# Will this change to a Trainium2 kernel pass its check?

The kernel runs 3 model parts in a row (tinyllama, hgrn, minicpm2) on the 8 cores of one Trainium2 chip. It is written with Tile and Bass and kept as a source tree under src/, which a build step joins into one file. The check builds it, runs it in the instruction-level simulator with the race detector on, and compares the outputs with a reference. The source before the change passes.

## The change

~~~diff
--- a/src/common/consts.py
+++ b/src/common/consts.py
@@ -9,7 +9,8 @@
     ("warm", 1024, FIRST, LAST),
     ("turn", 256, FIRST, "attn"),
     ("mask", 256, FIRST, "attn"),
-    ("landing", 8192, "up2", LAST, 2),
+    ("landingy0A", 8192, "up2", "qkv3"), ("landingy0B", 8192, "up2", "qkv3"),
+    ("landingy1A", 8192, "tail", LAST), ("landingy1B", 8192, "tail", LAST), ("landingy2", 6144, "tail", LAST),
     ("vec_rows", 256, FIRST, "qkv"),
     ("vec", 34 * 4, FIRST, LAST),
     ("tiny", 64, FIRST, LAST, 48),
@@ -42,8 +43,4 @@
     t = cx.tile("mask", [128, 128], BF16)
     nc.gpsimd.memset(t[:], 0.0)
     nc.gpsimd.affine_select(out=t[:], in_=t[:], compare_op=ALU.is_ge, fill=MASKED, base=0, pattern=[[-1, 128]], channel_multiplier=1)
-def landings(cx):
-    cx.live["landings"] = [cx.tile("landing", [128, 4096], BF16) for _ in range(2)]
-    for t in cx["landings"]:
-        cx.nc.gpsimd.memset(t[:], 0.0)
 
--- a/src/common/exchange.py
+++ b/src/common/exchange.py
@@ -3,69 +3,67 @@
 from src.common.ctx import F32
 GROUPS = [list(range(8))]
 ARMS = 256
-RING = 48
-LOOSE = 2
+SLOTS = 64
 ROWS = "R p f -> S p R f"
-TO_RANK0 = "rank0"
 class Exchange:
-    def __init__(self, cx, order):
-        self.cx, self.order, self.at, self.unread = cx, order, -1, {}
+    def __init__(self, cx, groups):
+        self.cx, self.groups, self.at, self.todo, self.unread = cx, groups, -1, [], {}
         self._open_next()
     def _open_next(self):
         self.at += 1
-        if self.at == len(self.order):
+        if self.at == len(self.groups):
             return
-        cx, (name, stream, tiles) = self.cx, self.order[self.at]
-        self._settle(stream)
-        if stream == TO_RANK0:
-            cx["landings"].reverse()
-            landing = [cx["landings"][0][:]]
-        else:
-            landing = [cx.tile(buffer, shape, dtype, chunk)[:] for buffer, chunk, shape, dtype in tiles]
-        slots = RING if self.at == 0 else 4 if len(tiles) > 1 else 2
-        self.opening = cx.tc.collective(replica_groups=GROUPS, shared_outs=landing, sems=slots, stream=stream, alternate_barrier_sems=stream == TO_RANK0)
+        cx, group = self.cx, self.groups[self.at]
+        self.todo = [name for name, _ in group]
+        self._settle()
+        landing = [cx.tile(buffer, shape, dtype, chunk)[:] for _, tiles in group for buffer, chunk, shape, dtype in tiles]
+        slots = SLOTS if self.at == 0 else 2 * len(landing)
+        self.opening = cx.tc.collective(replica_groups=GROUPS, shared_outs=landing, sems=slots, stream=f"group{self.at % 2}")
         self.cc = self.opening.__enter__()
         self.free = list(self.cc.sems)
-    def _close(self):
-        self.opening.__exit__(None, None, None)
-        self._open_next()
-    def _settle(self, stream):
-        old = list(self.unread)[:-LOOSE] if len(self.unread) > LOOSE else []
-        for key in [*old, *(k for k in self.unread if k[0] == stream)]:
-            if key in self.unread:
-                cc, slot, count, sources = self.unread.pop(key)
-                cc.wait_inc(slot, count, acquire_for_writing=sources, block_collective=True)
+        for name in self.todo:
+            if "landing" + name in cx.live:
+                cx.nc.vector.memset(cx["landing" + name][:], 0.0)
+    def _sent(self, name):
+        assert self.todo.pop(0) == name, name
+        if not self.todo:
+            self.opening.__exit__(None, None, None)
+            self._open_next()
+    def _settle(self, loose=2):
+        for key in list(self.unread)[: max(len(self.unread) - loose, 0)]:
+            cc, slot, count, sources = self.unread.pop(key)
+            cc.wait_inc(slot, count, acquire_for_writing=sources, block_collective=True)
     def finish(self):
-        for key in list(self.unread):
-            self._settle(key[0])
+        self._settle(0)
     def send(self, name, parts, form="repeat", last=True):
-        assert self.order[self.at][0] == name, (self.order[self.at], name)
+        assert self.todo[0] == name, (self.todo, name)
+        self._settle(6)
         cc, arrived, read = self.cc, self.free.pop(), self.free.pop()
         total = 0
         for dst, src, pattern in parts:
             total += cc.remote_dma_broadcast_einops(dst, src, remote_sem=arrived, local_sem=read, **{form: pattern})
         cc.wait_inc(arrived, total, acquire=[dst for dst, _, _ in parts])
         count = len(parts) * self.cx.nc.gpsimd.remote_dma_broadcast_local_sem_inc
-        self.unread[self.order[self.at][1], name, last] = (cc, read, count, [src for _, src, _ in parts])
+        self.unread[name, last] = (cc, read, count, [src for _, src, _ in parts])
         if last:
-            self._close()
+            self._sent(name)
     def send_192(self, name, full, half, sent_full, sent_half):
         self.send(name, [(full, sent_full, ROWS), (half[0:64, 1:9], sent_half, ROWS), (half[64:128, 0:8], sent_half, ROWS)])
     def send_words(self, name, dst, src):
         self.send(name, [(dst[:].bitcast(F32), src[:].bitcast(F32), ROWS)])
     def send_to_rank0(self, name, shape, src):
-        assert self.order[self.at][0] == name, (self.order[self.at], name)
-        cx, cc = self.cx, self.cc
+        assert self.todo[0] == name, (self.todo, name)
+        cx, cc, arrived = self.cx, self.cc, self.free.pop()
         rows, width = shape
-        dst = cx["landings"][0][:rows, : 8 * width].rearrange("p (r f) -> p r f", r=8)
+        dst = cx["landing" + name][:rows, : 8 * width].rearrange("p (r f) -> p r f", r=8)
         for arm in cx.tc.SwitchCoreId([mybir.EngineType.Pool], n=ARMS):
             rank = arm.logical % 8
             peer = _route(arm, rank, 0)
-            cc.remote_dma(dst[:, rank], src, remote_sem=cc.sems[0], pid=peer.peer_pid, routing_id=peer.peer_routing_id, dma_engine_mask=peer.peer_dma_mask)
+            cc.remote_dma(dst[:, rank], src, remote_sem=arrived, pid=peer.peer_pid, routing_id=peer.peer_routing_id, dma_engine_mask=peer.peer_dma_mask)
             if rank == 0:
                 engines = sum(bin(_route(arm, r, 0).peer_dma_mask).count("1") for r in range(8))
-                cc.wait_inc(cc.sems[0], engines, acquire=[dst])
-        self._close()
+                cc.wait_inc(arrived, engines, acquire=[dst])
+        self._sent(name)
         return dst
 def _route(arm, sender, receiver):
     return get_cc_xor_peer_info(arm.logical - arm.logical % 8 + sender, sender ^ receiver, node_id_4=arm.node_id_4)
--- a/src/hgrn/plan.py
+++ b/src/hgrn/plan.py
@@ -8,9 +8,9 @@
     ("keep", 768, "gatesA", "gatesB", 4), ("leave", 768, "gatesA", "gatesB", 2), ("feed", 768, "gatesA", "gatesB", 4),
     ("lift2", 768, "gatesA", "gatesB", 2), ("side2", 384, "gatesA", "gatesB", 4), ("trail", 768, "gatesA", "gatesB", 4),
     ("z", 384, "gatesA", "tail", 4), ("z_full", 3072, "upB", "proj2B"), ("z_half", 3456, "upB", "proj2B"),
-    ("xn2", 1536, "downB", "proj3", 2), ("xg2", 768, "downB", "qkv3", 2), ("xg2_all", 6144, "gatesA", "proj3", 2),
+    ("xn2", 1536, "downB", "proj3", 2), ("xg2", 768, "downB", "qkv3", 2), ("xg2_allA", 6144, "gatesA", "proj3"), ("xg2_allB", 6144, "up2", "proj3"),
     ("row4", 768, "mid", "proj3", 2), ("hid2", 1536, "mid", "proj3", 3),
-    ("part2", 6144, "up2", "up3", 2), ("recv2", 6144, "gatesB", "proj3", 2),
+    ("part2", 6144, "up2", "up3", 2), ("recv2A", 6144, "up2", "proj3"), ("recv2T", 768, "tail", "proj3"), ("recv2D", 5376, "tail", "proj3"),
     ("y1", 1536, "up2", "fin3"), ("x3", 100, "tail", "mix"), ("x3_all", 832, "tail", "qkv3"),
 ]
 def rows_192(name):
@@ -32,13 +32,11 @@
 def _half(c):
     every = [128, 8, 2 * c.n]
     return {
-        "z": ("z" + c.name, c.name, [("z_full", c.name, [128, 8, c.n], BF16), ("z_half", c.name, [128, 9, c.n], BF16)]),
-        "xg2": ("xg2" + c.name, c.name, [("xg2_all", c.name, every, BF16), ("sums_all", "xg2" + c.name, [8, c.n], F32)]),
-        "y1": ("y1" + c.name, "rank0", []),
+        "z": [("z_full", c.name, [128, 8, c.n], BF16), ("z_half", c.name, [128, 9, c.n], BF16)],
+        "xg2": [("xg2_all", c.name, every, BF16), ("sums_all", "xg2" + c.name, [8, c.n], F32)],
+        "y1": [("landing", "y1" + c.name, [128, 4096], BF16)],
     }
-def _part(c, stream):
-    return ("part2" + c.name, stream, [("recv2", c.name, [128, 8, 2 * c.n], BF16)])
-EXCHANGES = {name + c.name: item for c in (A, B) for name, item in _half(c).items()}
-EXCHANGES |= {"part2A": _part(A, "A"), "part2T": _part(TAIL, "T"), "part2D": _part(BODY, "B")}
-EXCHANGES["x3"] = ("x3", "T", [("x3_all", "", [128, 8, 50], BF16)])
+EXCHANGES = {name + c.name: tiles for c in (A, B) for name, tiles in _half(c).items()}
+EXCHANGES |= {"part2" + c.name: [("recv2", c.name, [128, 8, 2 * c.n], BF16)] for c in (A, TAIL, BODY)}
+EXCHANGES["x3"] = [("x3_all", "", [128, 8, 50], BF16)]
 
--- a/src/minicpm2/plan.py
+++ b/src/minicpm2/plan.py
@@ -9,8 +9,8 @@
     ("qz", 1880, "up2", "scores"), ("own3", 48, "up2", "mix"), ("spread3", 48, "mix", "mix"),
     ("p3", 1284, "scores", "mix"), ("pT3", 720, "mix", "mix"), ("p_new", 144, "up2", "mix"),
     ("m4", 768, "mix", "mix"), ("mA", 48, "mix", "fin3"), ("mB", 48, "mix", "fin3"),
-    ("m_full", 384, "tail", "proj3"), ("m_half", 432, "tail", "proj3"),
-    ("xn3", 192, "proj3", "proj3"), ("sq3", 96, "proj3", "proj3"), ("x4", 100, "proj3", "fin3"), ("x4_all", 832, "qkv3", "fin3"),
+    ("m_full", 384, "tail", "proj3"), ("m_half", 448, "tail", "proj3"),
+    ("xn3", 192, "proj3", "proj3"), ("sq3", 96, "proj3", "proj3"), ("x4", 100, "proj3", "fin3"), ("x4_all", 832, "tail", "fin3"),
     ("h4", KT * 24 * 2, "up3", "up3"), ("side3", 960, "up3", "up3"), ("hid3", 960, "up3", "up3"), ("hidT3", 192, "up3", "up3"),
     ("part3", 768, "up3", "fin3"), ("y2", 768, "fin3", "fin3"),
 ]
@@ -30,12 +30,12 @@
     Load("wq3", "up2", "qkv3", by_ktiles(KT, 320, 12, lambda ins: [(at, ins["minicpm2_w_" + x]) for at, x in ((0, "q"), (192, "k"), (256, "v"))])),
     Load("v_past", "gatesB", "mix", _past("minicpm2_v_past")),
     Load("wp3", "upA", "proj3", rows_192("minicpm2_w_o_own")),
-    Load("wgu3", "qkv3", "up3", by_ktiles(KT, 960, 3, lambda ins: [(0, ins["minicpm2_w_gate"]), (480, ins["minicpm2_w_up"])])),
+    Load("wgu3", "scores", "up3", by_ktiles(KT, 960, 3, lambda ins: [(0, ins["minicpm2_w_gate"]), (480, ins["minicpm2_w_up"])])),
     Load("wd3", "mix", "up3", [([120, 4, 1536], _down)]),
 ]
 EXCHANGES = {
-    "m": ("m", "T", [("m_full", "", [128, 8, SEQS], BF16), ("m_half", "", [128, 9, SEQS], BF16)]),
-    "x4": ("x4", "T", [("x4_all", "", [128, 8, 50], BF16)]),
-    "y2": ("y2", "rank0", []),
+    "m": [("m_full", "", [128, 8, SEQS], BF16), ("m_half", "", [128, 9, SEQS], BF16)],
+    "x4": [("x4_all", "", [128, 8, 50], BF16)],
+    "y2": [("landing", "y2", [128, 8 * 384], BF16)],
 }
 
--- a/src/schedule.py
+++ b/src/schedule.py
@@ -11,9 +11,9 @@
 LOADS = p1.LOADS + p2.LOADS + p3.LOADS
 BUFFERS = consts.BUFFERS + p1.BUFFERS + p2.BUFFERS + p3.BUFFERS + [b for load in LOADS for b in load.buffers()]
 EXCHANGES = p1.EXCHANGES | p2.EXCHANGES | p3.EXCHANGES
-ORDER = (
-    "mixA", "mixB", "xg1A", "xg1B", "part1A", "y0gA", "zA", "xg2A", "part1B", "y0gB", "zB", "part2A", "xg2B",
-    "y0A", "part2T", "y0B", "x3", "m", "part2D", "y1A", "x4", "y1B", "y2",
+GROUPS = (
+    ("mixA", "mixB", "xg1A", "xg1B"), ("part1A",), ("y0gA",), ("zA",), ("xg2A", "part1B"), ("y0gB",), ("zB",),
+    ("part2A", "xg2B", "y0A", "y0B"), ("part2T", "x3", "m", "part2D", "y1A", "x4", "y1B", "y2"),
 )
 ORDERED = {getattr(mybir.EngineType, e) for e in ("PE", "Activation", "DVE", "Pool", "SP")}
 ANY = tuple(range(7))
@@ -37,18 +37,18 @@
     inputs.load(cx)
     inputs.load_small(cx)
     vectors.load(cx)
-    cx.stream.feed("wo1", "wgu1")
-    cx.exchange = Exchange(cx, [EXCHANGES[name] for name in ORDER])
+    cx.stream.feed("wo1", "wgu1", "wd1")
+    cx.exchange = Exchange(cx, [[(name, EXCHANGES[name]) for name in group] for group in GROUPS])
 def tinyllama(cx):
     qkv1.run(cx)
     consts.build(cx)
+    attention.run(cx, {1: lambda: attention.send(cx, A), 2: lambda: attention.send(cx, B)})
     vectors.turn(cx)
     gates.prepare(cx)
-    attention.run(cx, {1: lambda: attention.send(cx, A), 2: lambda: attention.send(cx, B)})
     go(project1.run(cx, A, 0), project1.run(cx, B, 1))
     up, scale = mlp1.up_by_rows(cx, A), mlp1.row(cx, A)
     cx.stream.hold(some(up, 1))
-    cx.stream.feed("wd1", "wg2", "wp2", "k_past", "wd2", "wp3")
+    cx.stream.feed("wg2", "wp2", "k_past", "wd2", "wp3")
     some(up, 6)
     some(scale, 1)
     some(up, 3)
@@ -92,7 +92,6 @@
     cx.stream.hold(some(gated, 1))
     cx.stream.feed("v_past")
     go(gated, scan.run(cx, B))
-    consts.landings(cx)
     qkv3.prepare(cx)
     go(up, mlp2.down(cx, A, ANY))
     projected = project2.run(cx, B, 6)
@@ -103,7 +102,7 @@
     go(projected, turning)
     tail, scale = mlp2.up(cx, TAIL, B, ANY, early=True), mlp2.row(cx, B)
     some(tail, 1)
-    go(scale, finish1.store(cx, A, 6), tail, mlp2.down(cx, TAIL, ANY), finish1.store(cx, B, 5))
+    go(scale, finish1.store(cx, A, 6), finish1.store(cx, B, 5), tail, mlp2.down(cx, TAIL, ANY))
 def minicpm2(cx):
     body = (unit for stage in (mlp2.up(cx, BODY, B, (0, 1, 2)), mlp2.down(cx, BODY, (0, 1, 2))) for unit in stage)
     go(finish2.reduce(cx, A, A, 6))
@@ -111,10 +110,10 @@
     go(finish2.reduce(cx, TAIL, B, 6))
     some(body, 1)
     asking = qkv3.run(cx)
-    cx.stream.hold(some(asking, 1))
-    cx.stream.feed("wgu3")
+    some(asking, 1)
     some(body, 1)
     go(asking)
+    cx.stream.feed("wgu3")
     scored = scores.run(cx)
     some(scored, 1)
     some(body, 1)
--- a/src/tinyllama/attention.py
+++ b/src/tinyllama/attention.py
@@ -1,55 +1,54 @@
-from src.common import matmul, softmax, transpose
+from src.common import softmax, transpose
 from src.common.ctx import BF16, F32
 from src.common.exchange import ROWS
 from src.tinyllama import qkv
 from src.tinyllama.config import HEADS, TT
-LAG_NORM, LAG_FLIP, LAG_MIX = 1, 2, 4
+LAG_FLIP, LAG_MIX = 1, 2
 def run(cx, after):
-    items = [(t, head) for t in range(TT) for head in range(HEADS)]
-    cx.live["mix_banks"] = [None] * (HEADS // 2)
+    items = [(t, pair) for t in range(TT) for pair in range(HEADS // 2)]
+    cx.live["mix_banks"] = [cx.bank([128, 384], F32, (4 + pair,)) for pair in range(HEADS // 2)]
     p, pT = {}, {}
+    qkv.tile(cx, 0)
     for n in range(len(items) + LAG_MIX):
         if n < len(items):
-            t, head = items[n]
-            if n == 0:
-                qkv.tile(cx, 0)
-            p[n] = _weights(cx, t, head)
-            matmul.keep_warm(cx, 512 if t < 2 else 256, 7)
-            if head == 1 and t + 1 < TT:
+            t, pair = items[n]
+            p[n] = _weights(cx, t, pair)
+            if pair == 0 and t + 1 < TT:
                 qkv.tile(cx, t + 1)
-        if 0 <= n - LAG_NORM < len(items):
-            weights, total = p[n - LAG_NORM]
-            softmax.normalise(cx, weights, total)
         if 0 <= n - LAG_FLIP < len(items):
-            pT[n - LAG_FLIP] = _flip(cx, p.pop(n - LAG_FLIP)[0], *items[n - LAG_FLIP])
+            pT[n - LAG_FLIP] = [_flip(cx, weights, total, items[n - LAG_FLIP][0]) for weights, total in p.pop(n - LAG_FLIP)]
         if 0 <= n - LAG_MIX:
-            t, head = items[n - LAG_MIX]
-            _mix(cx, pT.pop(n - LAG_MIX), t, head)
-            if head == HEADS - 1 and t in after:
+            t, pair = items[n - LAG_MIX]
+            _mix(cx, pT.pop(n - LAG_MIX), t, pair)
+            if pair == HEADS // 2 - 1 and t in after:
                 after[t]()
-def _weights(cx, t, head):
-    nc, at, keys = cx.nc, (head % 2) * 64, (t + 1) * 128
-    ps = cx.bank([128, keys], F32, (0, 1, 6))
-    q, k = cx["qT"][at : at + 64, head // 2, t * 128 : keys], cx["kT"][at : at + 64, :keys]
-    nc.tensor.matmul(ps[:], lhsT=q, rhs=k, start=True, stop=False)
-    nc.tensor.matmul(ps[:, t * 128 :], lhsT=cx["ident"][:], rhs=cx["mask"][:], start=False, stop=True)
-    p = cx.tile("p", [128, keys], BF16)
-    return p[:], softmax.exponents(cx, ps[:], p[:])
-def _flip(cx, p, t, head):
+def _weights(cx, t, pair):
+    nc, keys, out = cx.nc, (t + 1) * 128, []
+    banks = [cx.bank([128, keys], F32, (0, 1, 6)) for _ in range(2)]
+    for side, ps in enumerate(banks):
+        at = side * 64
+        q, k = cx["qT"][at : at + 64, pair, t * 128 : keys], cx["kT"][at : at + 64, :keys]
+        nc.tensor.matmul(ps[:], lhsT=q, rhs=k, start=True, stop=False)
+    for ps in banks:
+        nc.tensor.matmul(ps[:, t * 128 :], lhsT=cx["ident"][:], rhs=cx["mask"][:], start=False, stop=True)
+    for ps in banks:
+        p = cx.tile("p", [128, keys], BF16)
+        out.append((p[:], softmax.exponents(cx, ps[:], p[:])))
+    return out
+def _flip(cx, p, total, t):
     nc = cx.nc
+    softmax.normalise(cx, p, total)
     ps = cx.bank([128, t + 1, 128], BF16, (2, 3))
     for j in range(t + 1):
         transpose.to_bank(cx, ps[:, j, :], [(0, p[:, j * 128 : j * 128 + 128])])
     pT = cx.tile("pT", [128, t + 1, 128], BF16)
     nc.scalar.copy(pT[:], ps[:])
     return pT
-def _mix(cx, pT, t, head):
-    if t == 0 and head % 2 == 0:
-        cx["mix_banks"][head // 2] = cx.bank([128, 384], F32, (4 + head // 2,))
-    at = (head % 2) * 64
-    out = cx["mix_banks"][head // 2][at : at + 64, t * 128 : t * 128 + 128]
-    for j in range(t + 1):
-        cx.nc.tensor.matmul(out, lhsT=cx["v"][:, j, :], rhs=pT[:, j, :], start=j == 0, stop=j == t)
+def _mix(cx, both, t, pair):
+    for side, pT in enumerate(both):
+        out = cx["mix_banks"][pair][side * 64 : side * 64 + 64, t * 128 : t * 128 + 128]
+        for j in range(t + 1):
+            cx.nc.tensor.matmul(out, lhsT=cx["v"][:, j, :], rhs=pT[:, j, :], start=j == 0, stop=j == t)
 def send(cx, chunk):
     nc = cx.nc
     mixT = cx.tile("mixT", [128, 2, chunk.n], BF16)
--- a/src/tinyllama/plan.py
+++ b/src/tinyllama/plan.py
@@ -10,9 +10,9 @@
     ("qT", 1536, "qkv", "attn"), ("kT", 768, "qkv", "attn"), ("v", 384, "qkv", "attn"),
     ("p", 768, "attn", "attn", 5), ("pT", 768, "attn", "attn", 6),
     ("mixT", 768, "attn", "upA", 2), ("mix_all", 6144, "in", "proj", 2),
-    ("xn1", 1536, "proj", "mid", 2), ("xg1", 768, "proj", "upB", 2), ("xg1_allA", 6144, "attn", "upA"), ("xg1_allB", 6144, "attn", "upB"),
+    ("xn1", 1536, "proj", "mid", 2), ("xg1", 768, "proj", "upB", 2), ("xg1_allA", 6144, "in", "upA"), ("xg1_allB", 6144, "in", "upB"),
     ("row2", 768, "upA", "upB", 2), ("hid1A", 2304, "upA", "upB"), ("hid1B", 2304, "upA", "downB"),
-    ("part1", 6144, "upA", "gatesB"), ("recv1", 6144, "proj", "mid"),
+    ("part1", 6144, "upA", "gatesB"), ("recv1A", 6144, "proj", "upB"), ("recv1B", 6144, "gatesA", "mid"),
     ("y0", 768, "upB", "tail", 2), ("y0g", 768, "upB", "up2", 2), ("y0g_all", 6144, "upA", "gatesB"),
 ]
 def _p_major(name, chunk):
@@ -33,7 +33,7 @@
     Load("wq", "in", "qkv", [([128, 4, 256], _p_major("tinyllama_w_q", 4)(k)) for k in range(0, KT, 4)]),
     Load("wo1", "in", "proj", by_ktiles(KT, 256, 8, lambda ins: [(0, ins["tinyllama_w_o"])])),
     Load("wgu1", "in", "upB", by_ktiles(KT, 2 * HIDDEN + 64, 2, lambda ins: [(0, ins["tinyllama_w_gate"]), (HIDDEN + 64, ins["tinyllama_w_up"])])),
-    Load("wd1", "upA", "downB", _down + [([128, 1, 2048], _down_last, _pad)]),
+    Load("wd1", "in", "downB", _down + [([128, 1, 2048], _down_last, _pad)]),
 ]
 def join_ends(cx, piece):
     t = cx.stream.arrived["wgu1"][piece]
@@ -41,11 +41,11 @@
 def _half(c):
     every = [128, 8, 2 * c.n]
     return {
-        "mix": ("mix" + c.name, c.name, [("mix_all", c.name, every, BF16)]),
-        "xg1": ("xg1" + c.name, c.name, [("xg1_all", c.name, every, BF16), ("sums_all", "xg1" + c.name, [8, c.n], F32)]),
-        "part1": ("part1" + c.name, c.name, [("recv1", c.name, every, BF16)]),
-        "y0g": ("y0g" + c.name, c.name, [("y0g_all", c.name, every, BF16), ("sums_all", "y0g" + c.name, [8, c.n], F32)]),
-        "y0": ("y0" + c.name, "rank0", []),
+        "mix": [("mix_all", c.name, every, BF16)],
+        "xg1": [("xg1_all", c.name, every, BF16), ("sums_all", "xg1" + c.name, [8, c.n], F32)],
+        "part1": [("recv1", c.name, every, BF16)],
+        "y0g": [("y0g_all", c.name, every, BF16), ("sums_all", "y0g" + c.name, [8, c.n], F32)],
+        "y0": [("landing", "y0" + c.name, [128, 4096], BF16)],
     }
-EXCHANGES = {name + c.name: item for c in (A, B) for name, item in _half(c).items()}
+EXCHANGES = {name + c.name: tiles for c in (A, B) for name, tiles in _half(c).items()}
 
--- a/src/tinyllama/qkv.py
+++ b/src/tinyllama/qkv.py
@@ -1,4 +1,4 @@
-from src.common import matmul, norm, transpose
+from src.common import norm, transpose
 from src.common.ctx import ALU, BF16, F32
 from src.tinyllama import inputs
 from src.tinyllama.config import D, KT, TT
@@ -13,12 +13,12 @@
     for k in range(KT):
         if k == 4:
             inputs.spread(cx)
+        if k == 11:
+            _tables(cx)
         for ps, w in zip(banks, weights):
             nc.tensor.matmul(ps[:], lhsT=w(k), rhs=cx["h1"][:, k, :], start=k == 0, stop=k == KT - 1)
-    matmul.keep_warm(cx, 4096, 0)
     kv, q0, q1 = banks
     raw_kv, raw_q = cx.tile("raw_kv", [128, 384], BF16), cx.tile("raw_q", [128, 2, 384], BF16)
-    _tables(cx)
     nc.scalar.mul(raw_kv[0:64], kv[0:64], 0.125)
     nc.vector.tensor_copy(raw_q[:, 0, :], q0[:])
     nc.scalar.copy(raw_q[:, 1, :], q1[:])
~~~

## Review

The diff replaces the two shared landing tiles in src/common/consts.py by five landing buffers with lifetimes such as "up2" to "qkv3", and moves the calls of vectors.turn and gates.prepare. Which buffers stand in src/common/consts.py, and with what lifetimes?

~~~text
$ cat -n src/common/consts.py | sed -n '1,50p'
1	from src.common.ctx import ALU, BF16, F32
2	from src.common.timeline import FIRST, LAST
3	MASKED = -(2.0**100)
4	BUFFERS = [
5	    ("ident", 256, FIRST, LAST),
6	    ("ident32", 512, FIRST, LAST),
7	    ("ones32", 512, FIRST, LAST),
8	    ("ones", 2, FIRST, LAST),
9	    ("warm", 1024, FIRST, LAST),
10	    ("turn", 256, FIRST, "attn"),
11	    ("mask", 256, FIRST, "attn"),
12	    ("landing", 8192, "up2", LAST, 2),
13	    ("vec_rows", 256, FIRST, "qkv"),
14	    ("vec", 34 * 4, FIRST, LAST),
15	    ("tiny", 64, FIRST, LAST, 48),
16	    ("sums", 768, "proj", "proj3", 3),
17	    ("sums_all", 768, "proj", "tail", 4),
18	    ("pre", 1536, "upA", "proj3", 3),
19	    ("side", 384, "upA", "proj3", 3),
20	    ("lift", 384, "upA", "proj3", 2),
21	    ("sq", 768, "proj", "tail", 2),
22	    ("y_own", 1024, "up2", LAST, 2),
23	]
24	def _diagonal(nc, t, value, base, columns):
25	    nc.gpsimd.affine_select(out=t, in_=t, compare_op=ALU.not_equal, fill=value, base=base, pattern=[[-1, columns]], channel_multiplier=1)
26	def identity(cx, name, dtype):
27	    t = cx.tile(name, [128, 128], dtype)
28	    cx.nc.gpsimd.memset(t[:], 0.0)
29	    _diagonal(cx.nc, t[:], 1.0, 0, 128)
30	def warm(cx):
31	    cx.nc.vector.memset(cx.tile("warm", [128, 512], BF16)[:], 0.0)
32	def build(cx):
33	    nc = cx.nc
34	    nc.vector.memset(cx.tile("ones32", [128, 128], F32)[:], 1.0)
35	    nc.vector.memset(cx.tile("ones", [128, 1], BF16)[:], 1.0)
36	    t = cx.tile("turn", [128, 128], BF16)
37	    nc.gpsimd.memset(t[:], 0.0)
38	    for block in range(4):
39	        up = block % 2 == 0
40	        _diagonal(nc, t[:, block * 32 : block * 32 + 32], -1.0 if up else 1.0, -32 * block + (-32 if up else 32), 32)
41	    nc.vector.memset(cx.tile("ones_row", [1, 192], BF16)[:], 1.0)
42	    t = cx.tile("mask", [128, 128], BF16)
43	    nc.gpsimd.memset(t[:], 0.0)
44	    nc.gpsimd.affine_select(out=t[:], in_=t[:], compare_op=ALU.is_ge, fill=MASKED, base=0, pattern=[[-1, 128]], channel_multiplier=1)
45	def landings(cx):
46	    cx.live["landings"] = [cx.tile("landing", [128, 4096], BF16) for _ in range(2)]
47	    for t in cx["landings"]:
48	        cx.nc.gpsimd.memset(t[:], 0.0)
~~~

The file shows vec_rows living from FIRST to "qkv", and sums_all starting at "proj", which the diff's first group opens earlier, beside mix_all, while vectors.turn moves behind attention.run. From the vectors.turn hunk of src/schedule.py: where does src/common/vectors.py write vec_rows, and does turn read it?

~~~text
$ cat -n src/common/vectors.py | sed -n '1,45p'
1	from concourse import bass
2	from src.common.ctx import BF16, F32
3	ROWS = {
4	    "tinyllama_g_m": 0, "hgrn_g_a": 2, "hgrn_g_m": 4, "hgrn_b_u": 6, "hgrn_b_f": 8, "minicpm2_g_a": 10, "minicpm2_g_m": 22,
5	}
6	COUNT = 34
7	OWNED = ("hgrn_g_a", "hgrn_g_m")
8	def load(cx):
9	    nc = cx.nc
10	    t = cx.tile("vec_rows", [COUNT, 128], BF16)
11	    nc.vector.memset(t[:], 0.0)
12	    for name, row in ROWS.items():
13	        v = cx.ins[name]
14	        v = v[bass.ds((cx.pid % 6) * 256, 256)] if name in OWNED else v[:]
15	        queue = nc.sync if name in OWNED else nc.scalar
16	        full = v.shape[0] // 128
17	        queue.dma_start(out=t[row : row + full, :], in_=v[: full * 128].rearrange("(r c) -> r c", c=128))
18	        if v.shape[0] % 128:
19	            queue.dma_start(out=t[row + full : row + full + 1, : v.shape[0] % 128], in_=v[full * 128 :].rearrange("(r c) -> r c", r=1))
20	    b = cx.tile("bias_o", [1, 256], BF16)
21	    nc.sync.dma_start(out=b[:], in_=cx.ins["hgrn_b_o"][bass.ds((cx.pid % 6) * 256, 256)].unsqueeze(0))
22	def turn(cx):
23	    nc, t = cx.nc, cx["vec_rows"]
24	    ps = cx.bank([128, COUNT], BF16, (7,))
25	    nc.tensor.transpose(ps[:], t[:], cx["ident"][:COUNT, :COUNT])
26	    nc.vector.tensor_copy(cx.tile("vec", [128, COUNT], F32)[:], ps[:])
27	def columns(cx, name, count):
28	    return cx["vec"][:, ROWS[name] : ROWS[name] + count]
29	def column(cx, name, n=0):
30	    at = ROWS[name] + n
31	    return cx["vec"][:, at : at + 1]
~~~

Lines 23 to 26 show that turn transposes vec_rows on nc.tensor and copies to vec, so this read now follows attention.run, beyond the "qkv" end in src/common/consts.py line 13. From the FIRST and LAST import there: where are the buffers placed, where are stage names set, and where is vec_rows used?

~~~text
$ grep -rnE 'FIRST|LAST|BUFFERS|vec_rows|timeline|STAGES|def tile|def bank|\.place|def pack|"attn"|sums_all' src
src/main.py:7:def tile_stack_tinyllama_hgrn_minicpm2_kernel(tc, ins, outs):
src/minicpm2/plan.py:5:BUFFERS = [
src/schedule.py:12:BUFFERS = consts.BUFFERS + p1.BUFFERS + p2.BUFFERS + p3.BUFFERS + [b for load in LOADS for b in load.buffers()]
src/schedule.py:21:    places = arena.solve(BUFFERS)
src/common/ctx.py:8:        self.sbuf, self.psum, self.places = sbuf, psum, places
src/common/ctx.py:11:    def tile(self, name, shape, dtype, chunk=""):
src/common/ctx.py:12:        place = name + chunk if name + chunk in self.places else name
src/common/ctx.py:13:        offset, step, slots = self.places[place]
src/common/ctx.py:25:    def bank(self, shape, dtype, ring):
src/common/arena.py:2:from src.common.timeline import STAGE
src/common/consts.py:2:from src.common.timeline import FIRST, LAST
src/common/consts.py:4:BUFFERS = [
src/common/consts.py:5:    ("ident", 256, FIRST, LAST),
src/common/consts.py:6:    ("ident32", 512, FIRST, LAST),
src/common/consts.py:7:    ("ones32", 512, FIRST, LAST),
src/common/consts.py:8:    ("ones", 2, FIRST, LAST),
src/common/consts.py:9:    ("warm", 1024, FIRST, LAST),
src/common/consts.py:10:    ("turn", 256, FIRST, "attn"),
src/common/consts.py:11:    ("mask", 256, FIRST, "attn"),
src/common/consts.py:12:    ("landing", 8192, "up2", LAST, 2),
src/common/consts.py:13:    ("vec_rows", 256, FIRST, "qkv"),
src/common/consts.py:14:    ("vec", 34 * 4, FIRST, LAST),
src/common/consts.py:15:    ("tiny", 64, FIRST, LAST, 48),
src/common/consts.py:17:    ("sums_all", 768, "proj", "tail", 4),
src/common/consts.py:22:    ("y_own", 1024, "up2", LAST, 2),
src/common/vectors.py:10:    t = cx.tile("vec_rows", [COUNT, 128], BF16)
src/common/vectors.py:23:    nc, t = cx.nc, cx["vec_rows"]
src/common/timeline.py:2:    "in", "qkv", "attn", "proj",
src/common/timeline.py:16:FIRST, LAST = NAMES[0], NAMES[-1]
src/common/residual.py:24:    cx.exchange.send(name + chunk.name, [(cx["sums_all" + name + chunk.name][:], sums[:], "R p f -> S (R p) f")])
src/tinyllama/mlp.py:9:    return norm.gathered_row(cx, cx["sums_allxg1" + chunk.name][:], chunk.groups, D, "row2", (7,), chunk.name)
src/tinyllama/plan.py:5:BUFFERS = [
src/tinyllama/plan.py:8:    ("angles", 768, "in", "qkv", 2), ("turned", 1536, "qkv", "attn", 2), ("row1", 1536, "qkv", "qkv"),
src/tinyllama/plan.py:9:    ("raw_kv", 768, "qkv", "attn"), ("raw_q", 1536, "qkv", "attn"), ("rot", 1024, "attn", "attn", 6),
src/tinyllama/plan.py:10:    ("qT", 1536, "qkv", "attn"), ("kT", 768, "qkv", "attn"), ("v", 384, "qkv", "attn"),
src/tinyllama/plan.py:11:    ("p", 768, "attn", "attn", 5), ("pT", 768, "attn", "attn", 6),
src/tinyllama/plan.py:12:    ("mixT", 768, "attn", "upA", 2), ("mix_all", 6144, "in", "proj", 2),
src/tinyllama/plan.py:13:    ("xn1", 1536, "proj", "mid", 2), ("xg1", 768, "proj", "upB", 2), ("xg1_allA", 6144, "attn", "upA"), ("xg1_allB", 6144, "attn", "upB"),
src/tinyllama/plan.py:45:        "xg1": ("xg1" + c.name, c.name, [("xg1_all", c.name, every, BF16), ("sums_all", "xg1" + c.name, [8, c.n], F32)]),
src/tinyllama/plan.py:47:        "y0g": ("y0g" + c.name, c.name, [("y0g_all", c.name, every, BF16), ("sums_all", "y0g" + c.name, [8, c.n], F32)]),
(45 lines in all)
~~~

Sources of placement are src/common/arena.py, src/common/timeline.py and src/common/ctx.py, and the vec_rows uses printed are vectors.py lines 10 and 23. From those hits: how does arena.solve give offsets by stage, and what does it do with inclusive ends?

~~~text
$ grep -rnE . src/common/arena.py
1:import random
2:from src.common.timeline import STAGE
3:LIMIT = 207 * 1024
4:ALIGN = 32
5:TRIES = 2000
6:def solve(buffers):
7:    rows = []
8:    for name, size, first, last, *slots in buffers:
9:        step, slots = -(-size // ALIGN) * ALIGN, slots[0] if slots else 1
10:        rows.append((step * slots, name, STAGE[first], STAGE[last], step, slots))
11:    assert len({r[1] for r in rows}) == len(rows), "two buffers share a name"
12:    tops = []
13:    for seed in range(TRIES):
14:        shuffle = random.Random(seed)
15:        weight = {r[1]: r[0] * (r[3] - r[2] + 2) * shuffle.uniform(0.4, 1.0) for r in rows}
16:        places, top = _place(sorted(rows, key=lambda r: (-weight[r[1]], r[1])))
17:        if top <= LIMIT:
18:            return places
19:        tops.append(top)
20:    raise AssertionError(f"no room: {min(tops)}; needed by stage {_needed(rows)}")
21:def _place(rows):
22:    placed, places = [], {}
23:    for total, name, first, last, step, slots in rows:
24:        at = 0
25:        for low, high in sorted((o, o + t) for o, t, f, l in placed if f <= last and first <= l):
26:            if at + total <= low:
27:                break
28:            at = max(at, high)
29:        placed.append((at, total, first, last))
30:        places[name] = (at, step, slots)
31:    return places, max(o + t for o, t, _, _ in placed)
32:def _needed(rows):
33:    return {stage: sum(r[0] for r in rows if r[2] <= n <= r[3]) for stage, n in STAGE.items()}
~~~

In the last hits, src/common/ctx.py line 11 defines tile and line 25 defines bank, with places solved ahead. From those hits: does tile return a named SBUF slot, and does bank do likewise for PSUM?

~~~text
$ cat -n src/common/ctx.py | sed -n '1,60p'
1	from concourse import mybir
2	BF16, F32, I32 = mybir.dt.bfloat16, mybir.dt.float32, mybir.dt.int32
3	ALU, ACT = mybir.AluOpType, mybir.ActivationFunctionType
4	BANK = 2048
5	class Ctx:
6	    def __init__(self, tc, ins, outs, sbuf, psum, places):
7	        self.tc, self.nc, self.ins, self.outs = tc, tc.nc, ins, outs
8	        self.sbuf, self.psum, self.places = sbuf, psum, places
9	        self.live, self.turns = {}, {}
10	        self.pid = self.nc.sync.partition_id()
11	    def tile(self, name, shape, dtype, chunk=""):
12	        place = name + chunk if name + chunk in self.places else name
13	        offset, step, slots = self.places[place]
14	        turn = self.turns.get(place, 0)
15	        self.turns[place] = turn + 1
16	        size = 2 if dtype == BF16 else 4
17	        for n in shape[1:]:
18	            size *= n
19	        assert size <= step, f"{name}: {size} bytes in a buffer of {step}"
20	        t = self.sbuf.tile(list(shape), dtype, offset=offset + (turn % slots) * step, name=f"{name}{turn}")
21	        self.live[name + chunk] = t
22	        return t
23	    def __getitem__(self, name):
24	        return self.live[name]
25	    def bank(self, shape, dtype, ring):
26	        turn = self.turns.get(ring, 0)
27	        self.turns[ring] = turn + 1
28	        return self.psum.tile(list(shape), dtype, offset=ring[turn % len(ring)] * BANK, name=f"bank{ring[turn % len(ring)]}")
~~~

Arena lines 25 to 28 let buffers with disjoint stage ranges share bytes, and ctx.py line 20 asks self.sbuf.tile for a fixed offset; tracking is not shown there. From the diff's hunk that moves _tables in src/tinyllama/qkv.py: what does qkv allocate during and after attention, and in which order against the moved turn?

~~~text
$ cat -n src/tinyllama/qkv.py | sed -n '1,78p'
1	from src.common import matmul, norm, transpose
2	from src.common.ctx import ALU, BF16, F32
3	from src.tinyllama import inputs
4	from src.tinyllama.config import D, KT, TT
5	BANKS = (4, 5, 6)
6	def run(cx):
7	    nc = cx.nc
8	    inputs.join_kv(cx)
9	    for t in range(TT):
10	        inputs.turn(cx, t)
11	    banks = [cx.bank([128, 384], F32, (b,)) for b in BANKS]
12	    weights = [lambda k: cx["wkv"][:, k, :], *(lambda k, m=m: cx.stream.ktile("wq", k)[:, m * 128 : m * 128 + 128] for m in range(2))]
13	    for k in range(KT):
14	        if k == 4:
15	            inputs.spread(cx)
16	        for ps, w in zip(banks, weights):
17	            nc.tensor.matmul(ps[:], lhsT=w(k), rhs=cx["h1"][:, k, :], start=k == 0, stop=k == KT - 1)
18	    matmul.keep_warm(cx, 4096, 0)
19	    kv, q0, q1 = banks
20	    raw_kv, raw_q = cx.tile("raw_kv", [128, 384], BF16), cx.tile("raw_q", [128, 2, 384], BF16)
21	    _tables(cx)
22	    nc.scalar.mul(raw_kv[0:64], kv[0:64], 0.125)
23	    nc.vector.tensor_copy(raw_q[:, 0, :], q0[:])
24	    nc.scalar.copy(raw_q[:, 1, :], q1[:])
25	    nc.vector.tensor_copy(raw_kv[64:128], kv[64:128])
26	    cx.tile("qT", [128, 2, 384], BF16), cx.tile("kT", [128, 384], BF16), cx.tile("v", [128, TT, 64], BF16)
27	def _tables(cx):
28	    scale = cx.live["scale1"] = norm.scale_columns(cx, cx["sums1"][:], D)
29	    row = norm.row_broadcast(cx, scale, "row1", (7,))
30	    cx.live["tables"] = [cx.tile("turned", [128, 384], F32) for _ in range(2)]
31	    for ps, out in zip(cx["angle_banks"], cx["tables"]):
32	        cx.nc.vector.tensor_tensor(out=out[:], in0=ps[:], in1=row[:], op=ALU.mult)
33	def tile(cx, t):
34	    nc, tokens = cx.nc, slice(t * 128, t * 128 + 128)
35	    kv, q, qT, kT = cx["raw_kv"], cx["raw_q"], cx["qT"], cx["kT"]
36	    _rotate(cx, kv[0:64, tokens].unsqueeze(1), tokens, kT[0:64, tokens].unsqueeze(1))
37	    nc.scalar.copy(kT[64:128, tokens], kT[0:64, tokens])
38	    _rotate(cx, q[:, :, tokens], tokens, qT[:, :, tokens])
39	    ps = cx.bank([128, 64], BF16, (7,))
40	    transpose.to_bank(cx, ps, [(0, kv[64:128, tokens])])
41	    nc.vector.tensor_scalar(out=cx["v"][:, t, :], in0=ps[:], scalar1=cx["scale1"][:, t : t + 1], scalar2=None, op0=ALU.mult)
42	def _rotate(cx, raw, tokens, out):
43	    nc, (n, m, width) = cx.nc, raw.shape
44	    cos, sin = (x[:n, tokens].unsqueeze(1).to_broadcast([n, m, width]) for x in cx["tables"])
45	    swapped = cx.bank([128, m, width], F32, (7,))
46	    nc.tensor.matmul(swapped[:n], lhsT=cx["turn"][:n, :n], rhs=raw, start=True, stop=True)
47	    straight, crossed = cx.tile("rot", [128, m, width], F32), cx.tile("rot", [128, m, width], F32)
48	    nc.gpsimd.tensor_tensor(out=straight[:n], in0=raw, in1=cos, op=ALU.mult)
49	    nc.vector.tensor_tensor(out=crossed[:n], in0=swapped[:n], in1=sin, op=ALU.mult)
50	    nc.vector.tensor_tensor(out=out, in0=straight[:n], in1=crossed[:n], op=ALU.add)
~~~

Lines 28 to 32 show _tables writing the turned tiles from angle_banks, and line 47 shows rot allocated in every _rotate call, so rot tiles are taken before turn in the changed order. From ctx.py line 20 and the shared bytes: where does the library deal with tiles at overlapping bytes?

~~~text
$ grep -rnE '[Rr]eleased|[Oo]verlap|[Uu]se.after|[Ss]tale|no longer|evict' lib/concourse
(library or docs, not printed)
~~~

The hits in lib/concourse/tile_rust.pyi include a released flag at lines 75 and 101 and an overlap test of intervals at line 941. From the same offset argument of ctx.py line 20: do the docs pages state the rule for overlapping tiles and late readers?

~~~text
$ grep -rnE 'offset=|overlapping tile|same bytes|slot.*(wait|releas|free)|releas.*tile|tile.*releas|dead tile|older tile|later tile|deadlock' docs
(library or docs, not printed)
~~~

Docs page 02-tile.md under docs/trainium-docs/programming-models, at lines 48 to 62, covers hand-placed tiles that overlap, with a first-write wait on earlier tiles. From those lines: what becomes of an older tile's late reader whose bytes a newer tile claimed first?

~~~text
$ cat -n docs/trainium-docs/programming-models/02-tile.md | sed -n '40,92p'
(library or docs, not printed)
~~~

Line 48 says, of tiles placed with offset=, that the first write waits for the last use of tiles written earlier on its bytes. The hazards are the late vec_rows read, sums_all claimed ahead of "proj", and engine order. From ORDERED in the schedule diff: does each engine keep written order, and what runs around the moved calls?

~~~text
$ cat -n src/schedule.py | sed -n '8,62p'
8	from src.tinyllama import plan as p1, inputs, qkv as qkv1, attention, project as project1, mlp as mlp1, finish as finish1
9	from src.hgrn import plan as p2, gates, scan, project as project2, mlp as mlp2, finish as finish2
10	from src.minicpm2 import plan as p3, cache, qkv as qkv3, scores, mix, project as project3, mlp as mlp3, finish as finish3
11	LOADS = p1.LOADS + p2.LOADS + p3.LOADS
12	BUFFERS = consts.BUFFERS + p1.BUFFERS + p2.BUFFERS + p3.BUFFERS + [b for load in LOADS for b in load.buffers()]
13	EXCHANGES = p1.EXCHANGES | p2.EXCHANGES | p3.EXCHANGES
14	ORDER = (
15	    "mixA", "mixB", "xg1A", "xg1B", "part1A", "y0gA", "zA", "xg2A", "part1B", "y0gB", "zB", "part2A", "xg2B",
16	    "y0A", "part2T", "y0B", "x3", "m", "part2D", "y1A", "x4", "y1B", "y2",
17	)
18	ORDERED = {getattr(mybir.EngineType, e) for e in ("PE", "Activation", "DVE", "Pool", "SP")}
19	ANY = tuple(range(7))
20	def run(tc, ins, outs):
21	    places = arena.solve(BUFFERS)
22	    with tc.tile_pool(name="arena", bufs=1) as sbuf, tc.psum_pool(name="banks", bufs=1) as psum:
23	        cx = Ctx(tc, dict(ins), outs, sbuf, psum, places)
24	        owned = bass.ds((cx.pid % 6) * 256, 256)
25	        for name in ("hgrn_w_o", "minicpm2_w_o"):
26	            cx.ins[name + "_own"] = cx.ins[name][:, owned]
27	        cx.stream = Stream(cx, LOADS)
28	        with tc.manual_schedule(engines=ORDERED):
29	            start(cx)
30	            hgrn(cx, tinyllama(cx))
31	            minicpm2(cx)
32	            cx.exchange.finish()
33	def start(cx):
34	    consts.warm(cx)
35	    consts.identity(cx, "ident", BF16)
36	    consts.identity(cx, "ident32", F32)
37	    inputs.load(cx)
38	    inputs.load_small(cx)
39	    vectors.load(cx)
40	    cx.stream.feed("wo1", "wgu1")
41	    cx.exchange = Exchange(cx, [EXCHANGES[name] for name in ORDER])
42	def tinyllama(cx):
43	    qkv1.run(cx)
44	    consts.build(cx)
45	    vectors.turn(cx)
46	    gates.prepare(cx)
47	    attention.run(cx, {1: lambda: attention.send(cx, A), 2: lambda: attention.send(cx, B)})
48	    go(project1.run(cx, A, 0), project1.run(cx, B, 1))
49	    up, scale = mlp1.up_by_rows(cx, A), mlp1.row(cx, A)
50	    cx.stream.hold(some(up, 1))
51	    cx.stream.feed("wd1", "wg2", "wp2", "k_past", "wd2", "wp3")
52	    some(up, 6)
53	    some(scale, 1)
54	    some(up, 3)
55	    go(scale)
56	    some(up, 4)
57	    scale, down = mlp1.row(cx, B), mlp1.down(cx, A, ANY)
58	    some(scale, 1)
59	    go(up)
60	    up = mlp1.up(cx, B, early=True)
61	    some(up, 1)
62	    go(scale)
~~~

Lines 18 and 28 hold PE, Activation, DVE, Pool and SP under manual_schedule, so turn's PE read comes behind attention's PE work, and lines 41 to 43 open the exchange before qkv1.run. From the stage names there: which buffers or loads start at "in", "qkv", "attn" or "proj" and so compete for bytes with vec_rows and sums_all?

~~~text
$ grep -rnE '^ +.*("in", "|"qkv", "|"attn", "|"proj", "|FIRST, ").*|^STAGE|^NAMES|Load\("w' src
src/minicpm2/plan.py:30:    Load("wq3", "up2", "qkv3", by_ktiles(KT, 320, 12, lambda ins: [(at, ins["minicpm2_w_" + x]) for at, x in ((0, "q"), (192, "k"), (256, "v"))])),
src/minicpm2/plan.py:32:    Load("wp3", "upA", "proj3", rows_192("minicpm2_w_o_own")),
src/minicpm2/plan.py:33:    Load("wgu3", "qkv3", "up3", by_ktiles(KT, 960, 3, lambda ins: [(0, ins["minicpm2_w_gate"]), (480, ins["minicpm2_w_up"])])),
src/minicpm2/plan.py:34:    Load("wd3", "mix", "up3", [([120, 4, 1536], _down)]),
src/common/consts.py:10:    ("turn", 256, FIRST, "attn"),
src/common/consts.py:11:    ("mask", 256, FIRST, "attn"),
src/common/consts.py:13:    ("vec_rows", 256, FIRST, "qkv"),
src/common/consts.py:16:    ("sums", 768, "proj", "proj3", 3),
src/common/consts.py:17:    ("sums_all", 768, "proj", "tail", 4),
src/common/consts.py:21:    ("sq", 768, "proj", "tail", 2),
src/common/timeline.py:1:NAMES = (
src/common/timeline.py:2:    "in", "qkv", "attn", "proj",
src/common/timeline.py:15:STAGE = {name: n for n, name in enumerate(NAMES)}
src/tinyllama/plan.py:6:    ("x", 4096, "in", "qkv", 3), ("x_own", 1536, "in", "proj"), ("junk", 4096, "in", "qkv"), ("h1", 12288, "in", "qkv"),
src/tinyllama/plan.py:7:    ("sums1", 12, "in", "qkv"), ("gain1", 32, "in", "qkv"), ("wkv", 4096, "in", "qkv"),
src/tinyllama/plan.py:8:    ("angles", 768, "in", "qkv", 2), ("turned", 1536, "qkv", "attn", 2), ("row1", 1536, "qkv", "qkv"),
src/tinyllama/plan.py:9:    ("raw_kv", 768, "qkv", "attn"), ("raw_q", 1536, "qkv", "attn"), ("rot", 1024, "attn", "attn", 6),
src/tinyllama/plan.py:10:    ("qT", 1536, "qkv", "attn"), ("kT", 768, "qkv", "attn"), ("v", 384, "qkv", "attn"),
src/tinyllama/plan.py:11:    ("p", 768, "attn", "attn", 5), ("pT", 768, "attn", "attn", 6),
src/tinyllama/plan.py:12:    ("mixT", 768, "attn", "upA", 2), ("mix_all", 6144, "in", "proj", 2),
src/tinyllama/plan.py:13:    ("xn1", 1536, "proj", "mid", 2), ("xg1", 768, "proj", "upB", 2), ("xg1_allA", 6144, "attn", "upA"), ("xg1_allB", 6144, "attn", "upB"),
src/tinyllama/plan.py:15:    ("part1", 6144, "upA", "gatesB"), ("recv1", 6144, "proj", "mid"),
src/tinyllama/plan.py:32:    Load("wkv_raw", "in", "qkv", [([128, 2, KT, 64], _kv_piece)]),
src/tinyllama/plan.py:33:    Load("wq", "in", "qkv", [([128, 4, 256], _p_major("tinyllama_w_q", 4)(k)) for k in range(0, KT, 4)]),
src/tinyllama/plan.py:34:    Load("wo1", "in", "proj", by_ktiles(KT, 256, 8, lambda ins: [(0, ins["tinyllama_w_o"])])),
src/tinyllama/plan.py:35:    Load("wgu1", "in", "upB", by_ktiles(KT, 2 * HIDDEN + 64, 2, lambda ins: [(0, ins["tinyllama_w_gate"]), (HIDDEN + 64, ins["tinyllama_w_up"])])),
src/tinyllama/plan.py:36:    Load("wd1", "upA", "downB", _down + [([128, 1, 2048], _down_last, _pad)]),
src/hgrn/plan.py:6:    ("half_bias", 8, "in", "gatesB"), ("bias_o", 512, "in", "proj2B"), ("ones_row", 384, "in", "proj2B"),
src/hgrn/plan.py:24:    Load("wg2", "upA", "gatesB", by_ktiles(KT, 640, 4, lambda ins: [(0, ins["hgrn_w_f"]), (256, ins["hgrn_w_u"]), (448, ins["hgrn_w_y"])])),
src/hgrn/plan.py:25:    Load("wp2", "upA", "proj2B", rows_192("hgrn_w_o_own")),
src/hgrn/plan.py:26:    Load("wgu2", "gatesA", "proj3", by_ktiles(KT, 1024, 3, lambda ins: [(0, ins["hgrn_w_mgate"]), (512, ins["hgrn_w_mup"])])),
src/hgrn/plan.py:27:    Load("wd2", "upA", "proj3", by_ktiles(4, 1536, 2, lambda ins: [(0, ins["hgrn_w_mdown"])])),
~~~

Those lines list x, h1, sums1, angles, row1, rot, p and pT as ending by "attn", and sums_all as starting at "proj". From shared_outs in the diff's _open_next and block_collective in _settle: do the docs say whether the opening claims its landing bytes, and what a stream's next opening must await?

~~~text
$ grep -rnE 'shared_outs|block_collective|alternate_barrier_sems' docs
(library or docs, not printed)
~~~

The docs hit, 02-tile.md line 87, stands under pool reuse waits and asks that a signal allowing other cores to write a tile name that tile, through release= (or synchronizes= on nc.gpsimd.remote_sem_update) or a collective's shared_outs; it does not show when the opening claims bytes or what a stream's next opening awaits. Those points and the solved offsets stay open. Does the changed kernel get through the build, or does the scheduler meet a cycle of waits?

## Verdict

1. The diff groups exchanges. Group 0 holds mixA, mixB, xg1A and xg1B, and start opens it before qkv1.run. Previously _open_next opened each item after its predecessor's close.
2. That first opening now makes two sums_all tiles. xg1_allA and xg1_allB were widened to "in", but consts.py line 17 still starts sums_all at "proj". Arena lines 25 to 28 therefore let it share bytes with x, h1, angles, row1, rot, p or pT, which end by "attn".
3. The Tile page says of tiles placed with offset= that a tile's first write waits for the last use of tiles written earlier on its bytes. If the opening claims sums_all, a later row1 or rot write waits for the sums reader in mlp.py line 9, which schedule.py runs after attention. Lines 18 and 28 keep each engine in written order, so that wait closes a cycle. An opening held by inputs still in use may likewise block its engine.
4. vec_rows ends at "qkv" (line 13), yet turn now reads it on PE behind attention. An overlapping rot, p or pT would wait for turn while turn waits behind attention: the same cycle.
5. Attention's slots close on the diff: two p tiles per pair and a flip one step later need four of five; pT needs four of six.
6. Open: exact offsets, the opening's claim and the two loose reads when a stream reopens. The sums_all lifetime weighs most; a deadlock is likely.

Forecast: deadlock.

## The check

~~~text
tile_stack_tinyllama_hgrn_minicpm2.py: 41 modules, 1369 lines
E   concourse.bass_interp.DeadlockException: Deadlock detected!
E   Tile wg2.00_887 (needed by I-5043, InstRemoteWaitInc from src/common/stream.py:35) is waiting for a slot of tag 'offset=22528 bytes=5120 bufs=1 align_bytes=32' of pool 'arena' (bufs=1); live tiles on the bytes of that tag's free slots: mix_all1_249.
E   Tile row10_412 (needed by I-413, InstTensorCopy from src/common/norm.py:29) is waiting for a slot of tag 'offset=142656 bytes=1536 bufs=1 align_bytes=32' of pool 'arena' (bufs=1); live tiles on the bytes of that tag's free slots: sums_all0_251, sums_all1_253.
E   If tiles on the same bytes must be live at the same time, give one of them other bytes, for example with offset= or a larger ring window.
Core 0 deadlocked waiting for tile slot wg2.00_887 (space=SB, bytes=655360, tag=Some("offset=22528 bytes=5120 bufs=1 align_bytes=32_arena_95")) in I-5043
Core 0 deadlocked waiting for tile slot row10_412 (space=SB, bytes=196608, tag=Some("offset=142656 bytes=1536 bufs=1 align_bytes=32_arena_95")) in I-413
(cores stuck: [0]; every core's waits and its program are in check.log)
1 failed
~~~

## Finding the cause

The check answered that the scheduler met a cycle: row10 at norm.py line 29 waits for bytes held by sums_all0 and sums_all1, and wg2.00 waits on mix_all1. From those names: which waiting instructions and live tiles does check.log list for row1, sums_all, mix_all and vec_rows?

~~~text
$ grep -rnE 'sums_all|row10|vec_rows|mix_all1|wg2\.00' check.log
28410:Core 0 deadlocked waiting for tile slot wg2.00_887 (space=SB, bytes=655360, tag=Some("offset=22528 bytes=5120 bufs=1 align_bytes=32_arena_95")) in instruction I-5043
28411:Core 0 deadlocked waiting for tile slot row10_412 (space=SB, bytes=196608, tag=Some("offset=142656 bytes=1536 bufs=1 align_bytes=32_arena_95")) in instruction I-413
30018:I-890:  SP DMACopy out=[sym_ap(wg2.00_887)] in=[sym_ap(hgrn_w_f)] queue=qSPDynamicHW mode=Copy oob_is_err=True cce_op=AluOpType.bypass single_packet=False ant_dge_precooked=True  update:S[weights1]+=16 layer=timed_kernel
30019:I-891:  SP DMACopy no_sync_deps=[I-890] out=[sym_ap(wg2.00_887)] in=[sym_ap(hgrn_w_u)] queue=qSPDynamicHW mode=Copy oob_is_err=True cce_op=AluOpType.bypass single_packet=False ant_dge_precooked=True  update:S[weights1]+=16 layer=timed_kernel
30020:I-892:  SP DMACopy no_sync_deps=[I-891] out=[sym_ap(wg2.00_887)] in=[sym_ap(hgrn_w_y)] queue=qSPDynamicHW mode=Copy oob_is_err=True cce_op=AluOpType.bypass single_packet=False ant_dge_precooked=True  update:S[weights1]+=16 layer=timed_kernel
32846:E   Tile wg2.00_887 (needed by I-5043, InstRemoteWaitInc from src/common/stream.py:35) is waiting for a slot of tag 'offset=22528 bytes=5120 bufs=1 align_bytes=32' of pool 'arena' (bufs=1); live tiles on the bytes of that tag's free slots: mix_all1_249.
32847:E   Tile row10_412 (needed by I-413, InstTensorCopy from src/common/norm.py:29) is waiting for a slot of tag 'offset=142656 bytes=1536 bufs=1 align_bytes=32' of pool 'arena' (bufs=1); live tiles on the bytes of that tag's free slots: sums_all0_251, sums_all1_253.
~~~

check.log lines 28410 and 28411 show I-5043 waiting for the slot of wg2.00 and I-413 for that of row10; vec_rows is in none of the printed lines. From the sums_all range in src/common/consts.py line 18: does starting it at "in" remove this cycle?

The message names row10 at offset 142656, 1536 bytes, held by live sums_all0 and sums_all1. The diff's GROUPS puts xg1A and xg1B into the first group, so _open_next makes their sums_all tiles in start, before qkv1.run. src/common/consts.py still starts sums_all at "proj", and row1 covers "qkv" alone, so src/common/arena.py line 25 sees disjoint stages and lets both use the same bytes. The ACT copy I-413 at norm.py line 29 then waits for sums_all, whose reader in src/tinyllama/mlp.py line 9 comes after qkv and attention. ACT keeps written order under manual_schedule, so the wait never ends. The diff widened xg1_allA and xg1_allB to "in" but left sums_all. The wg2.00 wait on mix_all1 is likely a consequence, because mix_all cannot finish while qkv stands.

~~~diff
--- a/src/common/consts.py
+++ b/src/common/consts.py
@@ -15,7 +15,7 @@
     ("vec", 34 * 4, FIRST, LAST),
     ("tiny", 64, FIRST, LAST, 48),
     ("sums", 768, "proj", "proj3", 3),
-    ("sums_all", 768, "proj", "tail", 4),
+    ("sums_all", 768, "in", "tail", 4),
     ("pre", 1536, "upA", "proj3", 3),
     ("side", 384, "upA", "proj3", 3),
     ("lift", 384, "upA", "proj3", 2),
~~~

With sums_all reserved from "in", the arena keeps row1 and the other early tiles off its bytes, so the cycle at I-413 should go, and the wg2.00 wait likely with it. The check likely passes; a remaining risk is the new placement, where vec_rows, read by turn after attention, could share bytes with an attention tile.

~~~text
tile_stack_tinyllama_hgrn_minicpm2.py: 41 modules, 1369 lines
E   concourse.bass_interp.DeadlockException: Deadlock detected!
E   Tile wg2.00_887 (needed by I-5043, InstRemoteWaitInc from src/common/stream.py:35) is waiting for a slot of tag 'offset=22528 bytes=5120 bufs=1 align_bytes=32' of pool 'arena' (bufs=1); live tiles on the bytes of that tag's free slots: mix_all1_249.
E   Tile pT5_631 (needed by I-632, InstTensorCopy from src/tinyllama/attention.py:45) is waiting for a slot of tag 'offset=55872 bytes=512 bufs=1 align_bytes=32' of pool 'arena' (bufs=1); live tiles on the bytes of that tag's free slots: vec_rows0_156.
E   Tile bank3_662 (needed by I-663, InstMatmult from src/common/transpose.py:6) is waiting for a slot of tag 'offset=6144 bytes=2048 bufs=1 align_bytes=32' of pool 'banks' (bufs=1); all of that tag's slots are held by bank3_628.
E   If the tiles on a line above must be live at the same time, raise bufs= for their tag or give some of them another tag.
E   If tiles on the same bytes must be live at the same time, give one of them other bytes, for example with offset= or a larger ring window.
Core 0 deadlocked waiting for tile slot wg2.00_887 (space=SB, bytes=655360, tag=Some("offset=22528 bytes=5120 bufs=1 align_bytes=32_arena_95")) in I-5043
Core 0 deadlocked waiting for tile slot pT5_631 (space=SB, bytes=65536, tag=Some("offset=55872 bytes=512 bufs=1 align_bytes=32_arena_95")) in I-632
Core 0 deadlocked waiting for tile slot bank3_662 (space=PSUM, bytes=262144, tag=Some("offset=6144 bytes=2048 bufs=1 align_bytes=32_banks_98")) in I-663
(cores stuck: [0]; every core's waits and its program are in check.log)
1 failed
~~~

The cycle at row10 is gone; the check now names pT5_631, which waits at attention.py line 45 for bytes of live vec_rows0_156, so the lifetime of vec_rows decides. gates.prepare moved in the same hunk of src/schedule.py as turn: which tiles does it touch in src/hgrn/gates.py, so that their stage ranges can be compared?

~~~text
$ grep -rnE 'def prepare|half_bias|cx\.tile\(|cx\.bank\(|vectors\.|ones_row' src/hgrn/gates.py
5:def prepare(cx):
6:    half = cx.tile("half_bias", [128, 2], F32)
7:    cx.nc.vector.tensor_scalar(out=half[:], in0=vectors.columns(cx, "hgrn_b_f", 2), scalar1=1.5, scalar2=0.5, op0=ALU.add, op1=ALU.mult)
14:        ps[name] = cx.bank([128, n], F32, (bank,))
24:    sides = [cx.tile("side2", [rows, n], BF16) for rows in (128, 64)]
31:    pre, tanh = cx.tile("gate_pre", shape, F32), cx.tile("gate_tanh", shape, F32)
33:    nc.scalar.activation(out=tanh[:], in_=pre[:], func=ACT.Tanh, scale=0.5, bias=cx["half_bias"][:rows, n : n + 1])
34:    lift, feed = cx.tile("lift2", shape, F32), cx.tile("feed", shape, F32)
37:    keep, leave = cx.tile("keep", shape, F32), cx.tile("leave", shape, F32)
40:    nc.vector.scalar_tensor_tensor(out=feed[:], in0=lift[:], scalar=vectors.column(cx, "hgrn_b_u", n)[:rows], in1=leave[:], op0=ALU.add, op1=ALU.mult)
~~~

The lines show that prepare makes half_bias from two columns of vec; src/hgrn/plan.py line 6 gives half_bias the range "in" to "gatesB", which covers its new place behind attention. From vec_rows in src/common/consts.py line 14: does ending it at "attn" remove the wait of pT5, and does the kernel then pass?

The message names pT5_631 at offset 55872, waiting for live vec_rows0_156, and bank3_662 waiting for bank3_628. The diff moves vectors.turn behind attention.run in src/schedule.py, so the read of vec_rows at src/common/vectors.py line 25 now follows attention, while src/common/consts.py line 14 still ends vec_rows at "qkv". The arena therefore lets pT, an "attn" buffer, share its bytes. The copy into pT5 at attention.py line 45 waits for the release of vec_rows, which needs the transpose in turn; that transpose stands on PE behind attention's matmuls, and PE keeps written order. The bank3 wait is likely a consequence: the transposes into bank3_662 need bank3_628 freed by a stalled copy. The wg2.00 wait on mix_all1 likely follows too.

~~~diff
--- a/src/common/consts.py
+++ b/src/common/consts.py
@@ -11,7 +11,7 @@
     ("mask", 256, FIRST, "attn"),
     ("landingy0A", 8192, "up2", "qkv3"), ("landingy0B", 8192, "up2", "qkv3"),
     ("landingy1A", 8192, "tail", LAST), ("landingy1B", 8192, "tail", LAST), ("landingy2", 6144, "tail", LAST),
-    ("vec_rows", 256, FIRST, "qkv"),
+    ("vec_rows", 256, FIRST, "attn"),
     ("vec", 34 * 4, FIRST, LAST),
     ("tiny", 64, FIRST, LAST, 48),
     ("sums", 768, "proj", "proj3", 3),
~~~

With vec_rows kept through "attn", no buffer that starts at "attn" may take its bytes, so pT5 should get its slot and the waits on bank3 and mix_all1 likely go with it. The check likely passes; the remaining risk is a new placement that exposes another range too short for the changed order.

~~~text
tile_stack_tinyllama_hgrn_minicpm2.py: 41 modules, 1369 lines
E   concourse.bass_interp.DeadlockException: Deadlock detected!
E   Tile wgu3.00_3528 (needed by I-5143, InstRemoteWaitInc from src/common/stream.py:35) is waiting for a slot of tag 'offset=173376 bytes=5760 bufs=1 align_bytes=32' of pool 'arena' (bufs=1); live tiles on the bytes of that tag's free slots: xg21_2427.
E   If tiles on the same bytes must be live at the same time, give one of them other bytes, for example with offset= or a larger ring window.
Core 0 deadlocked waiting for tile slot wgu3.00_3528 (space=SB, bytes=737280, tag=Some("offset=173376 bytes=5760 bufs=1 align_bytes=32_arena_95")) in I-5143
(cores stuck: [0]; every core's waits and its program are in check.log)
1 failed
~~~

The pT5 cycle is gone; now wgu3.00 on SP waits at stream.py line 35 for bytes of xg21_2427, which src/hgrn/plan.py ends at "qkv3" while the diff starts wgu3 at "scores". From the unread list and _settle in src/common/exchange.py: which sends follow that of xg2B, from which sources, and where is finish called?

~~~text
$ grep -rnE 'exchange\.|_settle\(|self\.unread|"xg2"|tile\("part2"|tile\("x[34]"|"sums"' src
src/minicpm2/mix.py:39:    cx.exchange.send_192("m", cx["m_full"], cx["m_half"], mA[:], mB[:])
src/minicpm2/project.py:13:    xn, x4 = cx.tile("xn3", [128, 2, SEQS], F32), cx.tile("x4", [128, 50], BF16)
src/minicpm2/project.py:21:    cx.exchange.send_words("x4", cx["x4_all"], x4)
src/minicpm2/finish.py:5:    recv = cx.exchange.send_to_rank0("y2", (128, 384), cx["part3"][:])
src/schedule.py:32:            cx.exchange.finish()
src/common/consts.py:17:    ("sums", 768, "proj", "proj3", 3),
src/common/exchange.py:10:        self.cx, self.groups, self.at, self.todo, self.unread = cx, groups, -1, [], {}
src/common/exchange.py:18:        self._settle()
src/common/exchange.py:32:    def _settle(self, loose=2):
src/common/exchange.py:33:        for key in list(self.unread)[: max(len(self.unread) - loose, 0)]:
src/common/exchange.py:34:            cc, slot, count, sources = self.unread.pop(key)
src/common/exchange.py:37:        self._settle(0)
src/common/exchange.py:40:        self._settle(6)
src/common/exchange.py:47:        self.unread[name, last] = (cc, read, count, [src for _, src, _ in parts])
src/common/residual.py:16:    cx.exchange.send(name + chunk.name, [(every[:], sent[:].rearrange("p m t -> p (m t)"), ROWS)], last=False)
src/common/residual.py:22:    sums = cx.tile("sums", [1, n], F32)
src/common/residual.py:24:    cx.exchange.send(name + chunk.name, [(cx["sums_all" + name + chunk.name][:], sums[:], "R p f -> S (R p) f")])
src/common/residual.py:34:    every = cx.exchange.send_to_rank0(name + chunk.name, (rows, groups * 256), own[:].rearrange("p g c -> p (g c)"))
src/tinyllama/mlp.py:59:    cx.exchange.send("part1" + chunk.name, [(recv[:], part[:].rearrange("p s m t -> p s (m t)"), "R p S f -> S p R f")], form="rearrange")
src/tinyllama/attention.py:57:    cx.exchange.send("mix" + chunk.name, [(cx["mix_all" + chunk.name][:], mixT[:].rearrange("p m t -> p (m t)"), ROWS)])
src/hgrn/mlp.py:22:    out = cx.tile("part2", [128, 8, 2, n], BF16)
src/hgrn/mlp.py:32:    cx.exchange.send("part2" + part.name, [(recv[:], out[:].rearrange("p s m t -> p s (m t)"), "R p S f -> S p R f")], form="rearrange")
src/hgrn/project.py:12:    send(cx, chunk, ps, "hgrn_g_m", "xg2", "xn2")
src/hgrn/project.py:14:    residual.send_sums(cx, chunk, "xg2")
src/hgrn/plan.py:11:    ("xn2", 1536, "downB", "proj3", 2), ("xg2", 768, "downB", "qkv3", 2), ("xg2_allA", 6144, "gatesA", "proj3"), ("xg2_allB", 6144, "up2", "proj3"),
src/hgrn/plan.py:36:        "xg2": [("xg2_all", c.name, every, BF16), ("sums_all", "xg2" + c.name, [8, c.n], F32)],
src/hgrn/finish.py:14:    x3, sq = cx.tile("x3", [128, 50], BF16), cx.tile("sq", [128, 2, 24], BF16)
src/hgrn/finish.py:19:    cx.exchange.send_words("x3", cx["x3_all"], x3)
src/hgrn/scan.py:15:    cx.exchange.send_192("z" + chunk.name, cx["z_full" + chunk.name], cx["z_half" + chunk.name], sent[0][:], sent[1][:])
~~~

finish stands at schedule.py line 32, behind all of minicpm2, and _settle(6) at exchange.py line 40 lets part2T, x3, m, part2D and x4 leave without dropping xg2B. Where are wait_inc and block_collective described in lib/concourse/tile.py?

~~~text
$ grep -rnE 'block_collective|def wait_inc|acquire_for_writing' lib/concourse/tile.py
(library or docs, not printed)
~~~

The hits point to lib/concourse/tile.py: the rule text from line 607 and the wait_inc docstring at lines 727 to 771. From those: may a block_collective wait on a read slot stand inside a collective that is still open, or does it conflict with later sends or with a reuse of the slot?

~~~text
$ cat -n lib/concourse/tile.py | sed -n '715,794p'
(library or docs, not printed)
~~~

The docstring in lib/concourse/tile.py says that such a wait runs on Pool: whatever the same collective sends, signals or waits for afterwards stays behind it on the Pool queue until the count is reached, while collectives of other streams or replica groups are not held back unless they take that semaphore. The rule text that the hits placed at lines 607 to 679 may also bear on waits executed inside the block.

~~~text
$ cat -n lib/concourse/tile.py | sed -n '600,679p'
(library or docs, not printed)
~~~

The deadlock itself rests on xg21 being held by an unread send. From the schedule hunk around store and send in src/schedule.py: in what order do the y0, part2T, x3, wgu3 and y1 steps follow?

~~~text
$ cat -n src/schedule.py | sed -n '94,145p'
94	    go(gated, scan.run(cx, B))
95	    qkv3.prepare(cx)
96	    go(up, mlp2.down(cx, A, ANY))
97	    projected = project2.run(cx, B, 6)
98	    cx.stream.hold(some(projected, 1))
99	    cx.stream.feed("wq3")
100	    cx.spare = (2, 3)
101	    some(turning, 3)
102	    go(projected, turning)
103	    tail, scale = mlp2.up(cx, TAIL, B, ANY, early=True), mlp2.row(cx, B)
104	    some(tail, 1)
105	    go(scale, finish1.store(cx, A, 6), finish1.store(cx, B, 5), tail, mlp2.down(cx, TAIL, ANY))
106	def minicpm2(cx):
107	    body = (unit for stage in (mlp2.up(cx, BODY, B, (0, 1, 2)), mlp2.down(cx, BODY, (0, 1, 2))) for unit in stage)
108	    go(finish2.reduce(cx, A, A, 6))
109	    some(body, 1)
110	    go(finish2.reduce(cx, TAIL, B, 6))
111	    some(body, 1)
112	    asking = qkv3.run(cx)
113	    some(asking, 1)
114	    some(body, 1)
115	    go(asking)
116	    cx.stream.feed("wgu3")
117	    scored = scores.run(cx)
118	    some(scored, 1)
119	    some(body, 1)
120	    go(scored)
121	    cx.stream.feed("wd3")
122	    go(mix.run(cx))
123	    go(body, finish2.store(cx, A, 2))
124	    go(project3.run(cx))
125	    matmul.keep_warm(cx, 8192, 3)
126	    go(finish2.reduce(cx, BODY, B, 2))
127	    matmul.keep_warm(cx, 6144, 3)
128	    up = mlp3.up(cx)
129	    some(up, 1)
130	    go(finish2.store(cx, B, 0), up, mlp3.down(cx), finish3.run(cx))
~~~

schedule.py line 105 runs both finish1.store calls before minicpm2; lines 116, 123 and 130 put wgu3's feed, then the finish2.store calls around the x4 send; line 32 puts finish last. From these: does dropping old sends before each send to rank 0 free xg21 in time, and does the kernel pass?

The message names wgu3.00 on SP, at stream.py line 35, waiting for bytes of live xg21. The diff starts wgu3 at "scores", so it may lie on xg2, which ends at "qkv3". The source of xg2B is freed when _settle executes the wait on its read slot. The last opening drops unread entries except the newest two, which are the two sends of xg2B. In that group, part2T, x3, m, part2D and x4 make at most six unread entries before the x4 send, so the diff's _settle(6) in send never fires there, and send_to_rank0 settles nothing. xg2B therefore stays held until finish at schedule.py line 32, behind mlp3, which needs wgu3. The old order settled at each opening. Settling to one entry in send_to_rank0 drops the first xg2B entry at y0A.

~~~diff
--- a/src/common/exchange.py
+++ b/src/common/exchange.py
@@ -55,6 +55,7 @@
         assert self.todo[0] == name, (self.todo, name)
         cx, cc, arrived = self.cx, self.cc, self.free.pop()
         rows, width = shape
+        self._settle(1)
         dst = cx["landing" + name][:rows, : 8 * width].rearrange("p (r f) -> p r f", r=8)
         for arm in cx.tc.SwitchCoreId([mybir.EngineType.Pool], n=ARMS):
             rank = arm.logical % 8
~~~

The y0A send drops the xg2B source before wgu3 is fed, and the y1 sends drop part2T, x3, m and part2D before finish. No buffer range changes, so the placement stays as it was. The build likely completes and the check likely passes; a risk is a fault that only the simulated run can show.

~~~text
tile_stack_tinyllama_hgrn_minicpm2.py: 41 modules, 1370 lines
Relative error of output 0 in the simulator: 4.647e-03
Relative error of output 1 in the simulator: 6.338e-03
Relative error of output 2 in the simulator: 6.594e-03
1 passed
~~~

The fix was run again with one part left out at a time (lines of the changed kernel):
- src/common/consts.py:14: needed; without it: E   concourse.bass_interp.DeadlockException: Deadlock detected!
- src/common/consts.py:18: needed; without it: E   concourse.bass_interp.DeadlockException: Deadlock detected!
- src/common/exchange.py:58: needed; without it: E   concourse.bass_interp.DeadlockException: Deadlock detected!

## Why

Tile's scheduler stopped the build on three holds in turn. The first group's opening makes sums_all before qkv1.run, but its range began at "proj", so row10 waited for sums_all0 and sums_all1. vec_rows ended at "qkv", yet vectors.turn reads it behind attention, so pT5 waited for it. wgu3.00 waited for xg21, a source of xg2B left unsettled until finish; self._settle(1) in send_to_rank0 settles it at y0A. Each wait was gone from the run after its patch, and leaving out any one patch brought a deadlock back.

The first try slipped in expecting the wg2.00 wait to go with row10's: the next run still printed it, beside pT5's wait for vec_rows0.

In these runs, builds deadlocked where a tile needed bytes whose release was ordered behind its own use.

Read before the verdict: src/common/consts.py:1-50, src/common/vectors.py:1-45, src/common/ctx.py:1-60, src/tinyllama/qkv.py:1-78, docs/trainium-docs/programming-models/02-tile.md:40-92, src/schedule.py:8-62.
